# Will this change to a Trainium2 kernel pass its check?

The kernel runs 3 model parts in a row (unet, mamba780, pythia1b) on the 8 cores of one Trainium2 chip. It is written with Tile and Bass and kept as a source tree under src/, which a build step joins into one file. The check builds it, runs it in the instruction-level simulator with the race detector on, and compares the outputs with a reference. The source before the change passes.

## The change

~~~diff
--- a/src/mamba/weights.py
+++ b/src/mamba/weights.py
@@ -1,6 +1,6 @@
 from concourse import bass
 from src.common import stream
-from src.mamba.config import GA, PG, TP, TV, U
+from src.mamba.config import GA, PG, TP, TV, U, WO
 def by_tiles(dst, src):
     head = src[0:1280].rearrange("(r x) c -> r x c", x=160)
     yield dst[:, 0:8], head[:, 0:128].rearrange("r x c -> x r c")
@@ -19,11 +19,12 @@
     ):
         at = stream.issue(kit, at, by_tiles(dst, src))
     return at
-def rest(kit):
-    m, ins, core = kit.m, kit.ins, kit.core["sync"]
-    at = stream.issue(kit, U, by_tiles(m["mu"], ins["mamba780_w_u"][:, bass.ds(core * 384, 384)]))
-    wo = ins["mamba780_w_o"].rearrange("(r p k) c -> p r (k c)", p=128, k=3)
-    return stream.issue(kit, at, [(m["mwo"].rearrange("p (r k) c -> p r (k c)", k=3), wo)])
+def values(kit):
+    u = kit.ins["mamba780_w_u"][:, bass.ds(kit.core["sync"] * 384, 384)]
+    return stream.issue(kit, U, by_tiles(kit.m["mu"], u))
+def output(kit):
+    wo = kit.ins["mamba780_w_o"].rearrange("(r p k) c -> p r (k c)", p=128, k=3)
+    return stream.issue(kit, WO, [(kit.m["mwo"].rearrange("p (r k) c -> p r (k c)", k=3), wo)])
 PARAM_LOADS = 6 + 2 + 4
 def params(kit):
     nc, m, ins = kit.nc, kit.m, kit.ins
--- a/src/schedule.py
+++ b/src/schedule.py
@@ -22,8 +22,9 @@
     at = mamba_weights.inputs(kit)
     pythia_weights.cache(kit, "pK", at)
     stream.hold(kit, recv[4], 16)
-    mamba_weights.rest(kit)
+    mamba_weights.values(kit)
     stream.hold(kit, recv[5], 48)
+    mamba_weights.output(kit)
     pythia_weights.cache(kit, "pV", V)
     pythia_weights.first(kit)
 def unet(kit, n):
~~~

## Review

The diff splits rest into values and output in src/mamba/weights.py and moves the second call behind stream.hold on recv[5] in src/schedule.py. Which calls stand before and after that hunk, and in what order does schedule.py run the readers of the loaded tiles?

~~~text
$ cat -n src/schedule.py | sed -n '1,80p'
1	from src.common import consts, pe, stream
2	from src.common.kit import N
3	from src.mamba import block, handover, out, prenorm, proj
4	from src.mamba import plan as mamba_plan
5	from src.mamba import weights as mamba_weights
6	from src.pythia import block as pythia_block
7	from src.pythia import cache, norm
8	from src.pythia import plan as pythia_plan
9	from src.pythia import weights as pythia_weights
10	from src.pythia.config import END, OUT, V
11	from src.unet import attn, conv, intake, output, weights
12	from src.unet import plan as unet_plan
13	GRANTS = 8
14	ROWS = [*consts.ROWS, *unet_plan.ROWS, *mamba_plan.ROWS, *pythia_plan.ROWS]
15	def early_loads(kit):
16	    recv = kit.s.recv
17	    weights.convs(kit)
18	    stream.hold(kit, recv[2], 64)
19	    weights.projections(kit, "kq")
20	    stream.hold(kit, recv[2], 112)
21	    weights.projections(kit, "v")
22	    at = mamba_weights.inputs(kit)
23	    pythia_weights.cache(kit, "pK", at)
24	    stream.hold(kit, recv[4], 16)
25	    mamba_weights.rest(kit)
26	    stream.hold(kit, recv[5], 48)
27	    pythia_weights.cache(kit, "pV", V)
28	    pythia_weights.first(kit)
29	def unet(kit, n):
30	    n = consts.build(kit, n)
31	    early_loads(kit)
32	    n = intake.run(kit, n)
33	    n = conv.first(kit, n, mamba_weights.params)
34	    n = conv.second(kit, n, pythia_weights.parameters)
35	    n = attn.run(kit, n)
36	    pe.warm(kit, 2, 16)
37	    n = output.run(kit, n)
38	    return cache.turn(kit, n, range(6), (2, 6))
39	def settle(kit, n):
40	    g, s = kit.nc.gpsimd, kit.s
41	    for lane, count in ((5, 64), (6, 64), (7, 16)):
42	        g.wait_ge(s.recv[lane], count)
43	        g.sem_inc(s.rows, 1)
44	    g.wait_ge(s.recv[0], 128)
45	    g.wait_ge(s.sent, n.sent)
46	    g.wait_ge(s.gone, 16 * GRANTS)
47	    for i in range(8):
48	        g.wait_ge(s.ring[i], 16 * ((END - 1 - i) // 8 + 1))
49	    g.sem_inc(s.settled, 1)
50	def run(kit):
51	    s, m, done = kit.s, kit.m, {}
52	    with kit.tc.tile_critical(name="all", done=done):
53	        n = unet(kit, N())
54	        turned = n.pe
55	        n = norm.setup(kit, n, 4)
56	        n = prenorm.setup(kit, n)
57	        pe.warm(kit, 1, 12)
58	        n = block.project(kit, n)
59	        stream.hold(kit, s.pe, turned)
60	        at = pythia_weights.rest(kit, "pwo", OUT)
61	        at = pythia_weights.rest(kit, "pdB", at)
62	        for name, group in (("pdA", 8), ("pdC", 17)):
63	            stream.hold(kit, s.pe, n.pe - proj.PE_END + group)
64	            at = pythia_weights.rest(kit, name, at)
65	        n = block.scan(kit, n)
66	        values = n.pool - 5
67	        rows = n
68	        n, qkv = pythia_block.project(kit, n)
69	        stream.hold(kit, s.pe, qkv.pe)
70	        pythia_weights.rest(kit, "pdD", at)
71	        n = pythia_block.attend(kit, n, qkv, values)
72	        settle(kit, n)
73	        done[s.act, rows.act] = [m["y0n"]]
74	        done[s.pool, rows.pool] = [m["y0n"]]
75	        done[s.act, n.act] = done[s.dve, n.dve] = [m["orow"]]
76	        done[s.pool, n.pool] = []
77	        for i, b in enumerate((2, 0, 1)):
78	            done[s.rows, i + 1] = [m[f"Z{b}"]]
79	        done[s.settled, 1] = [ap for name, ap in m.items() if name not in ("y0n", "orow", "Z0", "Z1", "Z2")] + kit.ps
80	    handover.store(kit)
~~~

Those lines show convs, two recv[2] holds, inputs, pK and a recv[4] hold before rest at lines 16 to 25, and readers started later through block.project and block.scan. The diff imports WO from src.mamba.config and uses U. Where are U, WO, V, OUT and END set, and who else uses these names?

~~~text
$ grep -rnE '\b(WO|U|V|OUT|END|GA|PG|START|CONV|FIRST)\b' src
src/mamba/proj.py:4:from src.mamba.config import DT, PG, U, Z
src/mamba/proj.py:37:    weights(kit, PG)
src/mamba/proj.py:52:    weights(kit, U)
src/mamba/config.py:12:GA, TV, TP, PARAM_ROWS = 0, 12, 24, 32
src/mamba/config.py:14:PG, Z, DT, U, WO, END = 32, 38, 44, 51, 57, 58
src/mamba/plan.py:4:V = 69824
src/mamba/plan.py:9:    ("mpg", V, (128, 12, 256), BF16, U_IN, M_PROJ),
src/mamba/plan.py:49:    ("vde", V, (128, 2, 384), BF16, M_SSD, M_SSD),
src/mamba/plan.py:50:    ("pn", V + 1536, (128, 2, 128), BF16, M_SSD, M_SSD),
src/mamba/plan.py:51:    ("gT", V + 2048, (128, 3, 128), BF16, M_SSD, P_AT),
src/mamba/plan.py:52:    ("H", V + 2816, (128, 2, 384), BF16, M_SSD, P_AT),
src/mamba/plan.py:53:    ("ys", V + 4352, (128, 3, 400), BF16, M_SSD, P_AT),
src/mamba/weights.py:3:from src.mamba.config import GA, PG, TP, TV, U
src/mamba/weights.py:14:    at = PG
src/mamba/weights.py:24:    at = stream.issue(kit, U, by_tiles(m["mu"], ins["mamba780_w_u"][:, bass.ds(core * 384, 384)]))
src/mamba/weights.py:33:    loads = [(rows[GA : GA + 8], head[:, 0:128])]
src/mamba/weights.py:34:    loads += [(rows[GA + 8 + a : GA + 9 + a], head[:, 128 + 16 * a : 144 + 16 * a].unsqueeze(0)) for a in range(2)]
src/mamba/weights.py:35:    loads += [(rows[GA + 10 : GA + 11], g[1280:1408].unsqueeze(0))]
src/mamba/weights.py:36:    loads += [(rows[GA + 11 : GA + 12, 0:96], g[1440:1536].unsqueeze(0)), (rows[GA + 11 : GA + 12, 96:128], g[1408:1440].unsqueeze(0))]
src/mamba/out.py:4:from src.mamba.config import COLS, EPS, WO
src/mamba/out.py:20:    pe.wait_ge(s.ring[WO % 8], 16 * (WO // 8 + 1))
src/mamba/prenorm.py:3:from src.mamba.config import EPS, GA, PARAM_ROWS, TP, TV
src/mamba/prenorm.py:43:        v.tensor_scalar_mul(m["xg"][:, t], x[:, t % 10] if t < 11 else m["dup"], m["pm"][:, GA + t : GA + t + 1]).then_inc(s.dve)
src/pythia/norm.py:4:from src.pythia.config import BA, BD, BM, BO, EPS, GA, GM
src/pythia/norm.py:58:    for k, (name, gain, shift) in enumerate((("hA", GA, BA), ("hM", GM, BM))):
src/pythia/config.py:2:TILES, TOK, FIRST, SEQS, PAST, FF = 16, 32, 8, 24, 128, 1024
src/pythia/config.py:19:GA, BA, GM, BM, BO, BD, BU = 0, 16, 32, 48, 64, 80, 96
src/pythia/config.py:20:K, V, QKV, UP, OUT, DOWN, END = 50, 58, 59, 62, 66, 67, 71
src/pythia/final.py:4:from src.pythia.config import FIRST
src/pythia/final.py:16:        pe.matmul(ps[:, lo:hi], m["identb"], m["xs"][:, lo % 12 : lo % 12 + hi - lo, FIRST:], start=lo == 0, stop=False)
src/pythia/attn.py:4:from src.pythia.config import FIRST, QKV, V
src/pythia/attn.py:53:        t = FIRST + b
src/pythia/attn.py:65:    v.tensor_copy(m["s32"][:, FIRST:], kit.ps[5][:, FIRST:32]).then_inc(s.dve)
src/pythia/attn.py:101:    nc.tensor.wait_ge(s.ring[V % 8], 16 * (V // 8 + 1))
src/pythia/attn.py:105:            at = 32 * e + FIRST + b
src/pythia/attn.py:106:            mm = nc.tensor.matmul(mix[:, at : at + 1], m["pV"][:, b, 128 * e : 128 * e + 128], m["pTb"][:, FIRST + b : FIRST + b + 1], start=True, stop=True)
src/pythia/attn.py:111:    nc.vector.tensor_tensor(m["mixT"][:, :, FIRST:], mix[:, :, FIRST:], m["prod"][:, :, FIRST:], ALU.add).then_inc(s.dve)
src/pythia/ffn.py:3:from src.pythia.config import BU, DOWN, FIRST, OUT, UP
src/pythia/ffn.py:50:    pe.wait_ge(s.ring[OUT % 8], 16 * (OUT // 8 + 1))
src/pythia/ffn.py:65:    nc.vector.tensor_copy(m["part"], kit.ps[4].rearrange("p (c t) -> p c t", c=16)[:, :, FIRST:]).then_inc(s.dve)
(47 lines in all)
~~~

Both halves of the diff pass a starting index to stream.issue, and schedule.py lines 18 to 26 call stream.hold. How does src/common/stream.py choose the ring semaphore from that index, which engine does it use, and what does hold wait on?

~~~text
$ cat -n src/common/stream.py | sed -n '1,50p'
1	from src.common.kit import RING
2	def hold(kit, sem, value):
3	    kit.nc.sync.wait_ge(sem, value)
4	def issue(kit, first, loads, engine=None):
5	    q, ring = engine or kit.nc.sync, kit.s.ring
6	    loads = list(loads)
7	    for i, (dst, src) in enumerate(loads, first):
8	        if i >= RING:
9	            q.wait_ge(ring[i % RING], 16 * (i // RING))
10	        q.dma_start(out=dst, in_=src).then_inc(ring[i % RING], 16)
11	    return first + len(loads)
12	def rows(tensor):
13	    return tensor.rearrange("(t p) c -> p t c", p=128)
~~~

The grep gives U 51, WO 57 and pythia V 58, and stream.issue works in index order on nc.sync, with ring index modulo RING. A reader of WO stands in src/mamba/out.py line 20. Which engine waits there for mwo, and what follows on that engine before or after any send that raises recv[5]?

~~~text
$ cat -n src/mamba/out.py | sed -n '1,60p'
1	from src.common import exchange, rms
2	from src.common.kit import ALU, AX
3	from src.common.arena import F32
4	from src.mamba.config import COLS, EPS, WO
5	from src.mamba.ssd import LANE
6	GATHERED = {2: 32, 0: 32, 1: 144}
7	ZLANE = {2: 5, 0: 6, 1: 7}
8	def run(kit, n, b, bank):
9	    nc, m, s = kit.nc, kit.m, kit.s
10	    v, pe, g = nc.vector, nc.tensor, nc.gpsimd
11	    Y, r, ps = m[f"Y{b}"], m["mrs"][:, b], kit.ps[bank][:, 0:COLS]
12	    v.wait_ge(s.recv[LANE[b]], GATHERED[b])
13	    sums = Y[:, :, 384:386].bitcast(F32).rearrange("p r one -> p (r one)")
14	    v.tensor_reduce(r[:, 0:1], sums, AX.X, ALU.add).then_inc(s.dve)
15	    v.wait_ge(s.dve, n.dve + 1)
16	    rms.shifted(kit, r[:, 0:1], r[:, 0:1], 1.0 / 3072.0, EPS).then_inc(s.dve)
17	    g.wait_ge(s.dve, n.dve + 2)
18	    rms.inverse_root(kit, r[:, 1:2], r[:, 0:1]).then_inc(s.pool)
19	    pe.wait_ge(s.recv[LANE[b]], GATHERED[b])
20	    pe.wait_ge(s.ring[WO % 8], 16 * (WO // 8 + 1))
21	    pe.wait_ge(s.dve, n.dve)
22	    pe.wait_ge(s.act, n.act)
23	    for k in range(24):
24	        lhs = Y[:, k // 3, 128 * (k % 3) : 128 * (k % 3) + 128]
25	        mm = pe.matmul(ps, lhs, m["mwo"][:, k], start=k == 0, stop=k == 23)
26	    mm.then_inc(s.pe)
27	    v.wait_ge(s.pool, n.pool + 1)
28	    v.wait_ge(s.pe, n.pe + 1)
29	    v.scalar_tensor_tensor(m["yo"][:, b], ps, r[:, 1:2], m["xres"][:, b], ALU.mult, ALU.add).then_inc(s.dve)
30	    g.wait_ge(*((s.credit[2], 32) if b == 2 else (s.credit[3], 16)))
31	    g.wait_ge(s.dve, n.dve + 3)
32	    exchange.send(kit, ZLANE[b], m[f"Z{b}"], m["yo"][:, b])
33	    return n._replace(pe=n.pe + 1, dve=n.dve + 3, pool=n.pool + 1, sent=n.sent + 16)
34	def store(kit, b):
35	    kit.nc.sync.dma_start(out=kit.outs[1][128 * b : 128 * b + 128], in_=kit.m[f"Z{b}"].rearrange("p r c -> p (r c)"))
~~~

stream.hold is a plain nc.sync wait, so the moved mwo load now stands behind recv[5] at 48, a lane that out.py may feed. Where are the recv lanes raised, and where does every other engine wait on them or on the ring semaphores?

~~~text
$ grep -rnE 'recv|\.ring\b|RING|lane|exchange\.|grant' src
src/mamba/proj.py:10:        kit.nc.tensor.wait_ge(kit.s.ring[load % 8], 16 * (load // 8 + 1))
src/mamba/proj.py:173:    exchange.grant(kit, 1, [kit.m["Y2"], kit.m["Y0"], kit.m["Y1"]])
src/mamba/proj.py:174:    exchange.grant(kit, 2, [kit.m["Z2"]])
src/mamba/handover.py:10:        nc.tensor.wait_ge(s.recv[6], 48)
src/mamba/block.py:21:    exchange.grant(kit, 3, [m["Z0"], m["Z1"]])
src/mamba/block.py:22:    exchange.grant(kit, 0, [m["GP"]])
src/mamba/ssd.py:89:    exchange.send(kit, LANE[b], m[f"Y{b}"].bitcast(F32), ys[:, 0:386].bitcast(F32))
src/mamba/out.py:12:    v.wait_ge(s.recv[LANE[b]], GATHERED[b])
src/mamba/out.py:19:    pe.wait_ge(s.recv[LANE[b]], GATHERED[b])
src/mamba/out.py:20:    pe.wait_ge(s.ring[WO % 8], 16 * (WO // 8 + 1))
src/mamba/out.py:32:    exchange.send(kit, ZLANE[b], m[f"Z{b}"], m["yo"][:, b])
src/mamba/prenorm.py:33:        engine.wait_ge(s.recv[5], 48)
src/pythia/norm.py:23:        engine.wait_ge(s.recv[5], 64)
src/pythia/final.py:9:    exchange.send(kit, 0, m["GP"], m["part"].rearrange("p c t -> p (c t)"))
src/pythia/final.py:18:    pe.wait_ge(s.recv[0], 128)
src/pythia/attn.py:11:        pe.wait_ge(s.ring[load % 8], 16 * (load // 8 + 1))
src/pythia/attn.py:101:    nc.tensor.wait_ge(s.ring[V % 8], 16 * (V // 8 + 1))
src/pythia/ffn.py:9:        pe.wait_ge(s.ring[load % 8], 16 * (load // 8 + 1))
src/pythia/ffn.py:42:        pe.wait_ge(s.ring[load % 8], 16 * (load // 8 + 1))
src/pythia/ffn.py:50:    pe.wait_ge(s.ring[OUT % 8], 16 * (OUT // 8 + 1))
src/pythia/cache.py:5:    nc.tensor.wait_ge(s.ring[K % 8], 16 * (K // 8 + 1))
src/schedule.py:16:    recv = kit.s.recv
src/schedule.py:18:    stream.hold(kit, recv[2], 64)
src/schedule.py:20:    stream.hold(kit, recv[2], 112)
src/schedule.py:24:    stream.hold(kit, recv[4], 16)
src/schedule.py:26:    stream.hold(kit, recv[5], 48)
src/schedule.py:41:    for lane, count in ((5, 64), (6, 64), (7, 16)):
src/schedule.py:42:        g.wait_ge(s.recv[lane], count)
src/schedule.py:44:    g.wait_ge(s.recv[0], 128)
src/schedule.py:48:        g.wait_ge(s.ring[i], 16 * ((END - 1 - i) // 8 + 1))
src/common/kit.py:7:RING = 8
src/common/kit.py:19:        self.ring = [tc.alloc_semaphore(f"ring{i}") for i in range(RING)]
src/common/kit.py:21:        self.recv = [tc.alloc_semaphore(f"recv{i}", fresh=True) for i in range(LANES)]
src/common/stream.py:1:from src.common.kit import RING
src/common/stream.py:5:    q, ring = engine or kit.nc.sync, kit.s.ring
src/common/stream.py:8:        if i >= RING:
src/common/stream.py:9:            q.wait_ge(ring[i % RING], 16 * (i // RING))
src/common/stream.py:10:        q.dma_start(out=dst, in_=src).then_inc(ring[i % RING], 16)
src/common/exchange.py:1:def grant(kit, which, bufs):
src/common/exchange.py:3:def broadcast(kit, lane, dst, src, pattern, **sizes):
(73 lines in all)
~~~

The grep shows the waits on ring and recv; out.py line 20 waits for ring[1] at 128, and raisers of recv[5] were partly cut off. The diff adds functions named values and output to a tree that src/build.py joins. Does the join keep names of modules apart, or can these two collide with the module output or the local values of schedule.py?

~~~text
$ cat -n src/build.py | sed -n '1,80p'
1	"""Joins the modules under src/ into the graded kernel file: python src/build.py [output file].
2	
3	The modules import each other as usual, by full path: "from src.common.arena import place", "from src.common import arena".
4	The walk starts at src/main.py. In the joined file each module's top-level names get the module's path as a prefix, so two
5	modules may use the same name. Not supported: "import *", imports of src modules inside a function, look-ups of a
6	module's names by string (globals(), getattr on a module), assignments to another module's names.
7	"""
8	import ast
9	import json
10	import sys
11	from pathlib import Path
12	
13	SRC = Path(__file__).resolve().parent
14	NAME = (SRC / "NAME").read_text().strip()
15	FUNCS = (ast.FunctionDef, ast.AsyncFunctionDef, ast.Lambda)
16	COMPS = (ast.ListComp, ast.SetComp, ast.DictComp, ast.GeneratorExp)
17	
18	
19	def path_of(module):
20	    return SRC.parent / (module.replace(".", "/") + ".py")
21	
22	
23	def bound(nodes):
24	    """Names that these statements bind in their own scope."""
25	    out, todo = set(), list(nodes)
26	    while todo:
27	        n = todo.pop()
28	        if isinstance(n, (ast.FunctionDef, ast.AsyncFunctionDef, ast.ClassDef)):
29	            out.add(n.name)
30	        elif isinstance(n, (ast.Import, ast.ImportFrom)):
31	            out |= {(a.asname or a.name).split(".")[0] for a in n.names}
32	        elif isinstance(n, COMPS):
33	            todo += [x for x in ast.walk(n) if isinstance(x, ast.NamedExpr)]
34	        elif not isinstance(n, ast.Lambda):
35	            if isinstance(n, ast.Name) and not isinstance(n.ctx, ast.Load):
36	                out.add(n.id)
37	            if isinstance(n, (ast.ExceptHandler, ast.MatchAs, ast.MatchStar)) and n.name:
38	                out.add(n.name)
39	            todo += ast.iter_child_nodes(n)
40	    return out
41	
42	
43	class Module:
44	    def __init__(self, name):
45	        self.name, self.text = name, path_of(name).read_text()
46	        self.tree = ast.parse(self.text, str(path_of(name)))
47	        self.prefix = "" if name == "src.main" else name.removeprefix("src.").replace(".", "_") + "__"
48	        self.names, self.modules, self.drop, self.edits, self.strong, self.futures = {}, {}, [], [], set(), []
49	        for n in ast.walk(self.tree):
50	            ours = isinstance(n, ast.ImportFrom) and (n.level or (n.module or "").split(".")[0] == "src")
51	            ours = ours or isinstance(n, ast.Import) and any(a.name.split(".")[0] == "src" for a in n.names)
52	            if ours and (n not in self.tree.body or getattr(n, "level", 0)):
53	                sys.exit(f"{path_of(name)}:{n.lineno}: import src modules at the top of the file, by full path")
54	            if ours:
55	                self.drop.append(n)
56	                for a in n.names:
57	                    if isinstance(n, ast.Import):
58	                        if not a.asname:
59	                            sys.exit(f"{path_of(name)}:{n.lineno}: write 'import {a.name} as x'")
60	                        self.modules[a.asname] = a.name
61	                    elif path_of(f"{n.module}.{a.name}").exists():
62	                        self.modules[a.asname or a.name] = f"{n.module}.{a.name}"
63	                    else:
64	                        self.names[a.asname or a.name] = (n.module, a.name, n.lineno)
65	            elif isinstance(n, ast.ImportFrom) and n.module == "__future__":
66	                self.drop.append(n)
67	        self.own = bound(n for n in self.tree.body if n not in self.drop)
68	        self.imports = list(dict.fromkeys([m for m, _, _ in self.names.values()] + list(self.modules.values())))
69	
70	    def resolve(self, name, at):
71	        if name in self.own:
72	            return self.name, self.prefix + name
73	        if name not in self.names:
74	            sys.exit(f"{at}: {self.name} has no name {name}")
75	        module, there, line = self.names[name]
76	        return load(module).resolve(there, f"{path_of(self.name)}:{line}")
77	
78	    def edit(self, line, col, old, new):
79	        if new != old:
80	            self.edits.append((line, col, old, new))
~~~

out.py line 25 reads mwo and lines 19 and 20 wait before it, with line 32 sending Z2 on lane 5. Which further lines place, read or write mwo, name its arena offset or phases, call by_tiles, or send and broadcast on the lanes that the holds of schedule.py wait for?

~~~text
$ grep -rnE 'mwo|by_tiles|mamba_weights\.|exchange\.(send|broadcast)|broadcast\(|def (send|grant)|^([A-Z0-9_]+, )+[A-Z0-9_]+ = range|M_PROJ.* =|U_IN.* =|"mu"' src
src/mamba/proj.py:53:    tile(kit, 0, m["mu"], 0)
src/mamba/proj.py:60:    tile(kit, 1, m["mu"], 128)
src/mamba/proj.py:64:    pe.matmul(kit.ps[6][:, 32:50], m["onesf"][:, 0:1].to_broadcast([128, 128]), flat, start=True, stop=True).then_inc(s.pe)
src/mamba/proj.py:71:    tile(kit, 0, m["mu"], 256)
src/mamba/proj.py:138:            v.tensor_tensor(out, val, m[f][:, b, 2 * k : 2 * k + 2].unsqueeze(2).to_broadcast([128, 2, 64]), ALU.mult).then_inc(s.dve)
src/mamba/proj.py:148:    v.tensor_tensor(m["dA"], m["dt"], m["aneg"].unsqueeze(1).to_broadcast([128, 3, 6]), ALU.mult).then_inc(s.dve)
src/mamba/decay.py:9:                nc.tensor.matmul(ps, m["dAb"][:, half, col : col + 1].to_broadcast([128, 128]), m["trib"], start=half == 0, stop=False)
src/mamba/decay.py:25:    m, f = kit.m, kit.m["skp"][:, head : head + count].unsqueeze(2).to_broadcast([128, count, 64])
src/mamba/plan.py:8:    ("mu", 60608, (128, 12, 384), BF16, U_IN, M_PROJ),
src/mamba/plan.py:10:    ("mwo", 76928, (128, 24, 192), BF16, U_IN, M_OUT),
src/mamba/weights.py:4:def by_tiles(dst, src):
src/mamba/weights.py:20:        at = stream.issue(kit, at, by_tiles(dst, src))
src/mamba/weights.py:24:    at = stream.issue(kit, U, by_tiles(m["mu"], ins["mamba780_w_u"][:, bass.ds(core * 384, 384)]))
src/mamba/weights.py:26:    return stream.issue(kit, at, [(m["mwo"].rearrange("p (r k) c -> p r (k c)", k=3), wo)])
src/mamba/weights.py:40:    loads += [(m[dst], ins["mamba780_" + n].partition_broadcast(128)) for dst, n in (("dtb", "dt_bias"), ("alog", "a_log"), ("skp", "skip"))]
src/mamba/ssd.py:9:    return col.unsqueeze(2).to_broadcast([128, 6, 64])
src/mamba/ssd.py:89:    exchange.send(kit, LANE[b], m[f"Y{b}"].bitcast(F32), ys[:, 0:386].bitcast(F32))
src/mamba/out.py:25:        mm = pe.matmul(ps, lhs, m["mwo"][:, k], start=k == 0, stop=k == 23)
src/mamba/out.py:32:    exchange.send(kit, ZLANE[b], m[f"Z{b}"], m["yo"][:, b])
src/mamba/prenorm.py:62:        lhs = m["rst"][:, b : b + 1].to_broadcast([128, 128])
src/pythia/norm.py:50:        mm = pe.matmul(rows[:, i], st[:, col : col + 1].to_broadcast([32, 128]), m["identf"][R, R], start=True, stop=True)
src/pythia/norm.py:54:    v.tensor_tensor(m["xh"], m["xs"], rows[:, 0:1].to_broadcast([128, 12, 32]), ALU.subtract).then_inc(s.dve)
src/pythia/norm.py:56:    v.tensor_tensor(m["xh"], m["xh"], rows[:, 1:2].to_broadcast([128, 12, 32]), ALU.mult).then_inc(s.dve)
src/pythia/norm.py:61:            g, b = (m["pp"][:, i + lo : i + hi].unsqueeze(2).to_broadcast([128, width, 32]) for i in (gain, shift))
src/pythia/final.py:5:def send(kit, n):
src/pythia/final.py:9:    exchange.send(kit, 0, m["GP"], m["part"].rearrange("p c t -> p (c t)"))
src/pythia/final.py:23:    v.tensor_tensor(m["fin"], ps, m["bsum"].unsqueeze(2).to_broadcast([128, 16, 24]), ALU.add).then_inc(s.dve)
src/pythia/attn.py:23:    cos, sin = (m["cs"][:, i : i + 1].to_broadcast([128, 2, 32]) for i in range(2))
src/pythia/attn.py:92:    pe.matmul(new, m["pr"][:, 128:129].to_broadcast([32, 128]), m["identf"][0:32, 0:32], start=True, stop=True).then_inc(s.pe)
src/pythia/attn.py:95:    v.tensor_tensor(m["prod"], m["qkvT"][:, 4:6], new.unsqueeze(1).to_broadcast([128, 2, 32]), ALU.mult).then_inc(s.dve)
src/pythia/weights.py:27:        q.dma_start(out=m["cs"][:, i], in_=ins["pythia1b_" + name].rearrange("a k -> (a k)").partition_broadcast(128)).then_inc(sem, 16)
src/pythia/ffn.py:27:    bias = m["pp"][:, BU : BU + 8].unsqueeze(2).to_broadcast([128, 8, 32])
src/schedule.py:22:    at = mamba_weights.inputs(kit)
src/schedule.py:25:    mamba_weights.rest(kit)
src/schedule.py:33:    n = conv.first(kit, n, mamba_weights.params)
src/common/arena.py:5:(U_IN, U_C1, U_C2, U_QKV, U_AT, U_O, M_PRE, M_PROJ, M_SSD, M_OUT, P_LN, P_QKV, P_AT, P_FF, P_END) = range(15)
src/common/rms.py:6:    half = half.to_broadcast([half.shape[0], value.shape[1]]) if value.shape[1] > 1 else half
src/common/exchange.py:1:def grant(kit, which, bufs):
src/common/exchange.py:2:    kit.nc.gpsimd.remote_sem_update_broadcast(kit.s.credit[which], kit.s.gone, release=bufs)
src/common/exchange.py:3:def broadcast(kit, lane, dst, src, pattern, **sizes):
(58 lines in all)
~~~

build.py lines 3 to 6 and 47 prefix the top-level names of src/mamba/weights.py, so values and output do not collide; plan.py line 10 places mwo at 76928 from U_IN to M_OUT. In src/mamba/weights.py, does by_tiles yield exactly the six loads that make U 51 run to WO 57?

~~~text
$ cat -n src/mamba/weights.py | sed -n '1,50p'
1	from concourse import bass
2	from src.common import stream
3	from src.mamba.config import GA, PG, TP, TV, U
4	def by_tiles(dst, src):
5	    head = src[0:1280].rearrange("(r x) c -> r x c", x=160)
6	    yield dst[:, 0:8], head[:, 0:128].rearrange("r x c -> x r c")
7	    for a in range(2):
8	        yield dst[:, 8 + a], head[:, 128 + 16 * a : 144 + 16 * a]
9	    yield dst[:, 10], src[1280:1408]
10	    yield dst[0:96, 11], src[1440:1536]
11	    yield dst[96:128, 11], src[1408:1440]
12	def inputs(kit):
13	    m, ins, core = kit.m, kit.ins, kit.core["sync"]
14	    at = PG
15	    for dst, src in (
16	        (m["mpg"], ins["mamba780_w_u"][:, 3072:3328]),
17	        (m["mz"][:, :, 0:384], ins["mamba780_w_z"]),
18	        (m["mz"][:, :, 384:390], ins["mamba780_w_dt"][:, bass.ds(core * 6, 6)]),
19	    ):
20	        at = stream.issue(kit, at, by_tiles(dst, src))
21	    return at
22	def rest(kit):
23	    m, ins, core = kit.m, kit.ins, kit.core["sync"]
24	    at = stream.issue(kit, U, by_tiles(m["mu"], ins["mamba780_w_u"][:, bass.ds(core * 384, 384)]))
25	    wo = ins["mamba780_w_o"].rearrange("(r p k) c -> p r (k c)", p=128, k=3)
26	    return stream.issue(kit, at, [(m["mwo"].rearrange("p (r k) c -> p r (k c)", k=3), wo)])
27	PARAM_LOADS = 6 + 2 + 4
28	def params(kit):
29	    nc, m, ins = kit.nc, kit.m, kit.ins
30	    core, rows = nc.scalar.partition_id(), m["mrows"]
31	    g, taps = ins["mamba780_g_a"], ins["mamba780_taps"]
32	    head = g[0:1280].rearrange("(r x) -> r x", x=160)
33	    loads = [(rows[GA : GA + 8], head[:, 0:128])]
34	    loads += [(rows[GA + 8 + a : GA + 9 + a], head[:, 128 + 16 * a : 144 + 16 * a].unsqueeze(0)) for a in range(2)]
35	    loads += [(rows[GA + 10 : GA + 11], g[1280:1408].unsqueeze(0))]
36	    loads += [(rows[GA + 11 : GA + 12, 0:96], g[1440:1536].unsqueeze(0)), (rows[GA + 11 : GA + 12, 96:128], g[1408:1440].unsqueeze(0))]
37	    loads += [(rows[TV : TV + 12], taps[:, bass.ds(core * 384, 384)].rearrange("j (t k) -> j t k", k=128))]
38	    loads += [(rows[TP : TP + 8], taps[:, 3072:3328].rearrange("j (t k) -> j t k", k=128))]
39	    loads += [(m["gob"], ins["mamba780_g_o"].rearrange("(p k) -> p k", k=3))]
40	    loads += [(m[dst], ins["mamba780_" + n].partition_broadcast(128)) for dst, n in (("dtb", "dt_bias"), ("alog", "a_log"), ("skp", "skip"))]
41	    for dst, src in loads:
42	        nc.scalar.dma_start(out=dst, in_=src).then_inc(kit.s.par[2], 16)
~~~

prenorm.py line 33 waits for recv[5] at 48 and out.py line 32 sends on lane 5 for Z2, while the other raisers of the lane were cut off. Which lines of src/unet send, with which lanes, and which waits stand on those paths?

~~~text
$ grep -rnE 'exchange|recv|collective|remote|send|LANE|hold|issue|ring\[|s\.sync|\.sync\b' src/unet
src/unet/intake.py:2:from src.common import consts, exchange, groupnorm, params
src/unet/intake.py:13:    nc.tensor.wait_ge(s.ring[X], 16)
src/unet/intake.py:74:    exchange.grant(kit, 0, [m["G"]])
src/unet/output.py:1:from src.common import exchange, groups
src/unet/output.py:9:    pe.wait_ge(s.recv[2], 128)
src/unet/output.py:10:    pe.wait_ge(s.recv[3], 16)
src/unet/output.py:11:    pe.wait_ge(s.ring[WO % 8], 16 * (WO // 8 + 1))
src/unet/output.py:24:    pe.wait_ge(s.recv[4], 16)
src/unet/output.py:44:        exchange.send(kit, lane, m["G0"][:, 0:8, lo:hi], m["hs"][:, lo:hi])
src/unet/output.py:46:        exchange.send_rem(kit, lane, m["G0"][:, :, lo:hi], m["hr"][:, lo:hi])
src/unet/attn.py:2:from src.common import exchange, softmax
src/unet/attn.py:19:            pe.wait_ge(s.ring[load % 8], 16 * (load // 8 + 1))
src/unet/attn.py:157:    exchange.grant(kit, 1, [m["Gm"]])
src/unet/attn.py:161:    exchange.grant(kit, 2, [m["G0"]])
src/unet/attn.py:165:        exchange.send(kit, lane, m["Gm"][:, :, lo:hi], m["hs"][:, lo:hi])
src/unet/conv.py:1:from src.common import exchange, groupnorm, groups
src/unet/conv.py:25:                nc.tensor.wait_ge(s.ring[at % 8], 16 * (at // 8 + 1))
src/unet/conv.py:100:    exchange.grant(kit, 0, [kit.m["G"]])
src/unet/weights.py:9:    stream.issue(kit, X, [(m["xo"], kit.ins["unet_x"].rearrange("(b p) c -> p b c", p=128))])
src/unet/weights.py:13:    q, m = kit.nc.sync, kit.m
src/unet/weights.py:27:        at = stream.issue(kit, at, loads[:4])
src/unet/weights.py:29:        stream.hold(kit, kit.s.recv[0], 32)
src/unet/weights.py:31:    return stream.issue(kit, at, loads)
src/unet/weights.py:36:        stream.hold(kit, kit.s.recv[lane], 32)
src/unet/weights.py:45:    return stream.issue(kit, at, loads)
src/unet/weights.py:48:        kit.core["sync"] = kit.nc.sync.partition_id()
src/unet/weights.py:53:        stream.issue(kit, at, [(kit.m["wo"], src)])
src/unet/share.py:1:from src.common import exchange
src/unet/share.py:10:def send_main(kit, rnd, lane, dst, src):
src/unet/share.py:11:    (exchange.send_woven if rnd < 2 else exchange.send)(kit, lane, dst[:, 0:8], src)
src/unet/share.py:12:def send_rem(kit, rnd, lane, dst, src):
src/unet/share.py:14:        exchange.send_woven(kit, lane, dst[:, 8:10], src)
src/unet/share.py:16:        exchange.send_rem(kit, lane, dst, src)
src/unet/share.py:19:    send_main(kit, rnd, 2, dst, aff[:, 0])
src/unet/share.py:20:    send_rem(kit, rnd, 2, dst, aff[0:32, 1])
src/unet/share.py:23:    send_main(kit, rnd, i, kit.m["G"][:, :, lo:hi], kit.m["hs"][:, lo:hi])
src/unet/share.py:26:    send_rem(kit, rnd, i, kit.m["G"][:, :, lo:hi], kit.m["hr"][:, lo:hi])
src/unet/share.py:30:    v.wait_ge(s.recv[2], COUNT[rnd])
src/unet/share.py:32:        v.wait_ge(s.recv[i], COUNT[rnd])
~~~

by_tiles yields six loads at lines 6 to 11, so U 51 plus 6 is WO 57 and the ring count is unchanged. The unet grep shows sends with a lane at output.py lines 44 and 46. What must those sends wait for, could it depend on mwo or on any load behind the hold, and which lanes do they name?

~~~text
$ cat -n src/unet/output.py | sed -n '1,60p'
1	from src.common import exchange, groups
2	from src.common.kit import ALU
3	from src.unet import conv
4	from src.unet.config import WO
5	def project(kit, n):
6	    nc, m, s = kit.nc, kit.m, kit.s
7	    pe, w = nc.tensor, m["wo"]
8	    mine, other = kit.ps[0], kit.ps[3][0:32]
9	    pe.wait_ge(s.recv[2], 128)
10	    pe.wait_ge(s.recv[3], 16)
11	    pe.wait_ge(s.ring[WO % 8], 16 * (WO // 8 + 1))
12	    for t in range(8):
13	        g = groups.group(t)
14	        mm = pe.matmul(kit.ps[1][g], w[:, t, 128:160], m["Gm"][:, t, 0:512], start=t < 4, stop=t >= 4)
15	    mm.then_inc(s.pe)
16	    nc.scalar.wait_ge(s.pe, n.pe + 1)
17	    nc.scalar.copy(m["rp"], kit.ps[1]).then_inc(s.act)
18	    conv.bias(kit, mine, m["urow_o"], slice(0, 128), 512, start=True, stop=False)
19	    for t in range(8):
20	        pe.matmul(mine, w[:, t, 0:128], m["Gm"][:, t, 0:512], start=False, stop=False)
21	    pe.wait_ge(s.act, n.act + 1)
22	    pe.matmul(other, m["sel4"], m["rp"], start=True, stop=False)
23	    conv.bias(kit, other, m["urow_o"], slice(128, 160), 512, start=False, stop=False)
24	    pe.wait_ge(s.recv[4], 16)
25	    for out, cols in ((mine, slice(0, 128)), (other, slice(128, 160))):
26	        for t in (8, 9):
27	            mm = pe.matmul(out, w[:, t, cols], m["Gm"][:, 4 * t - 32 : 4 * t - 28, 512:640], start=False, stop=t == 9)
28	        mm.then_inc(s.pe)
29	def run(kit, n):
30	    nc, m, s = kit.nc, kit.m, kit.s
31	    v, g = nc.vector, nc.gpsimd
32	    project(kit, n)
33	    v.wait_ge(s.sent, n.sent)
34	    for group, dst, ps, x in (
35	        (2, m["hs"][:, 0:384], kit.ps[0][:, 0:384], m["x2"][:, 0:384]),
36	        (3, m["hr"], kit.ps[3][0:32], m["x2r"]),
37	        (3, m["hs"][:, 384:512], kit.ps[0][:, 384:512], m["x2"][:, 384:512]),
38	    ):
39	        v.wait_ge(s.pe, n.pe + group)
40	        v.tensor_tensor(dst, ps, x, ALU.add).then_inc(s.dve)
41	    g.wait_ge(s.credit[2], 16)
42	    for lane, lo, hi, first in ((5, 0, 384, 1), (6, 384, 512, 3)):
43	        g.wait_ge(s.dve, n.dve + first)
44	        exchange.send(kit, lane, m["G0"][:, 0:8, lo:hi], m["hs"][:, lo:hi])
45	        g.wait_ge(s.dve, n.dve + 2)
46	        exchange.send_rem(kit, lane, m["G0"][:, :, lo:hi], m["hr"][:, lo:hi])
47	    return n._replace(pe=n.pe + 3, act=n.act + 1, dve=n.dve + 3, sent=n.sent + 96)
~~~

schedule.py line 26 holds nc.sync until recv[5] reaches 48, after which mwo would be loaded into bytes from 76928, 24 times 192 BF16 long per partition. Which plan lines place tiles at offsets 64000 to 99999 or relative to a base, with which first and last phases?

~~~text
$ grep -rnE '^ +\(f?"[A-Za-z0-9_{}]+", ([6-9][0-9]{4}|[A-Z]+)|^[A-Z]+ = [6-9][0-9]{4}' src
src/mamba/plan.py:4:V = 69824
src/mamba/plan.py:8:    ("mu", 60608, (128, 12, 384), BF16, U_IN, M_PROJ),
src/mamba/plan.py:9:    ("mpg", V, (128, 12, 256), BF16, U_IN, M_PROJ),
src/mamba/plan.py:10:    ("mwo", 76928, (128, 24, 192), BF16, U_IN, M_OUT),
src/mamba/plan.py:12:    ("y0n", D, (128, 4, 1536), BF16, M_SSD, P_END),
src/mamba/plan.py:13:    ("xg", D + 12288, (128, 12, 384), BF16, M_PRE, M_PROJ),
src/mamba/plan.py:14:    ("up", D + 21504, (128, 5, 388), BF16, M_PROJ, M_PROJ),
src/mamba/plan.py:15:    ("uS", D + 25408, (128, 5, 384), BF16, M_PROJ, P_AT),
src/mamba/plan.py:16:    ("sz", D + 29248, (128, 3, 384), BF16, M_PROJ, P_AT),
src/mamba/plan.py:17:    ("rbc", D + 31552, (128, 384), F32, M_PRE, M_PROJ),
src/mamba/plan.py:18:    ("t1", D + 33088, (128, 384), F32, M_SSD, P_AT),
src/mamba/plan.py:19:    ("yb", D + 34624, (128, 384), BF16, M_SSD, P_AT),
src/mamba/plan.py:21:    ("dup", D, (128, 384), BF16, M_PRE, M_PRE),
src/mamba/plan.py:25:    ("pm", S, (128, 36), F32, M_PRE, P_AT),
src/mamba/plan.py:26:    ("rst", S + 160, (128, 3), F32, M_PRE, M_PROJ),
src/mamba/plan.py:27:    ("mrs", S + 192, (128, 3, 2), F32, M_OUT, P_AT),
src/mamba/plan.py:31:    ("aneg", S + 320, (128, 6), F32, M_PRE, M_PROJ),
src/mamba/plan.py:32:    ("wts", S + 352, (128, 10), BF16, M_PRE, M_PRE),
src/mamba/plan.py:33:    ("dx", S + 384, (128, 3, 6), F32, M_PROJ, M_PROJ),
src/mamba/plan.py:34:    ("dl", S + 480, (128, 3, 6), F32, M_PROJ, M_PROJ),
src/mamba/plan.py:35:    ("dt", S + 576, (128, 3, 6), F32, M_PROJ, P_AT),
src/mamba/plan.py:36:    ("dA", S + 672, (128, 3, 6), F32, M_PROJ, M_SSD),
src/mamba/plan.py:37:    ("lr", S + 768, (128, 3, 6), F32, M_PROJ, M_SSD),
src/mamba/plan.py:38:    ("nlr", S + 864, (128, 3, 6), F32, M_PROJ, P_AT),
src/mamba/plan.py:39:    ("elr", S + 960, (128, 3, 6), F32, M_PROJ, P_AT),
src/mamba/plan.py:40:    ("dte", S + 1056, (128, 3, 6), F32, M_PROJ, M_SSD),
src/mamba/plan.py:41:    ("ec", S + 1152, (128, 3, 6), F32, M_PROJ, P_AT),
src/mamba/plan.py:42:    ("dAb", C, (128, 2, 18), BF16, M_PROJ, P_AT),
src/mamba/plan.py:43:    ("trib", C + 96, (128, 128), BF16, U_IN, P_AT),
src/mamba/plan.py:44:    ("vT", S + 1312, (128, 3, 384), BF16, M_PROJ, P_AT),
src/mamba/plan.py:45:    ("vdt", S + 3616, (128, 3, 384), BF16, M_PROJ, P_AT),
src/mamba/plan.py:46:    ("vs", S + 5920, (128, 3, 384), BF16, M_PROJ, P_AT),
src/mamba/plan.py:47:    ("fd", S + 8224, (128, 6, 128), BF16, M_PROJ, P_AT),
src/mamba/plan.py:49:    ("vde", V, (128, 2, 384), BF16, M_SSD, M_SSD),
src/mamba/plan.py:50:    ("pn", V + 1536, (128, 2, 128), BF16, M_SSD, M_SSD),
src/mamba/plan.py:51:    ("gT", V + 2048, (128, 3, 128), BF16, M_SSD, P_AT),
src/mamba/plan.py:52:    ("H", V + 2816, (128, 2, 384), BF16, M_SSD, P_AT),
src/mamba/plan.py:53:    ("ys", V + 4352, (128, 3, 400), BF16, M_SSD, P_AT),
src/mamba/plan.py:55:    ("Y0", D + 12288, (128, 8, 386), BF16, M_SSD, P_AT),
src/mamba/plan.py:56:    ("Y1", D + 18464, (128, 8, 386), BF16, M_SSD, P_AT),
(91 lines in all)
~~~

prenorm.py line 33 was printed as a wait for recv[5] at 48, the same count as the hold in schedule.py line 26. Does that wait precede the grants and work that lead to the Z2 send on lane 5?

~~~text
$ cat -n src/mamba/block.py | sed -n '1,60p'
1	from src.common import exchange
2	from src.mamba import handover, out, prenorm, proj, ssd
3	def project(kit, n):
4	    xg_at = n.dve + 2
5	    n = prenorm.run(kit, n)
6	    return proj.run(kit, n, xg_at)
7	def scan(kit, n):
8	    m, s, g = kit.m, kit.s, kit.nc.gpsimd
9	    n = ssd.states(kit, n)
10	    n = ssd.chunk(kit, n, 0, n.pool)
11	    n = ssd.values(kit, n, 0)
12	    first = n.pool
13	    n = handover.block(kit, n, 2, (1, 2))
14	    n = ssd.chunk(kit, n, 1, first)
15	    n = out.run(kit, n, 2, 7)
16	    n = ssd.values(kit, n, 1)
17	    n = handover.block(kit, n, 0, (1, 2))
18	    n = handover.block(kit, n, 1, (1, 2))
19	    n = handover.block(kit, n, 3, (1, 2))
20	    g.wait_ge(s.act, n.act)
21	    exchange.grant(kit, 3, [m["Z0"], m["Z1"]])
22	    exchange.grant(kit, 0, [m["GP"]])
23	    return out.run(kit, n, 0, 0)
~~~

block.py runs prenorm, then proj, and out.run from scan. output.py line 44 sends lane 5 after PE, vector and credit waits, none of them naming mwo. The unet plan rows, exchange.py and prenorm.py around line 33 were not read, so those points remain likely. Does the changed kernel pass with the mwo load behind the recv[5] hold?

## Verdict

1. The change puts the mwo load behind the nc.sync hold for recv[5] at 48 (schedule.py:26); mu stays after recv[4] at 16. 2. Index: by_tiles yields six loads (weights.py:6-11), so U 51 leads to WO 57 (config.py:14). The issue order 51 to 58 is kept; load 57 still waits for ring[1] at 112 and raises it to 128 (stream.py:8-10). out.py:20 still waits for 128 before the matmuls of line 25, so the read is ordered. 3. Deadlock weighs most: out.run needs mwo, and its Z2 send uses lane 5. Yet the first lane 5 sends come from unet output.py:42-46, which schedule.py:37 places before block.project and block.scan; their printed waits name recv[2..4], unet's WO, sent, pe, act, dve and credit, not mwo. prenorm.py:33 also waits for 48. The hold therefore likely ends before mwo is needed. 4. Memory: mwo has its place from U_IN to M_OUT (plan.py:10), and the load only starts later, with the old hold still ahead. Overlapping rows of other plans were not all seen; likely closed. 5. Semaphores: the recv[5] wait keeps its value and loses only a predecessor; the lane's increments in exchange.py were not read, but are unchanged. 6. Names: build.py:3-6 prefixes values and output per module; rest of mamba_weights is called only at schedule.py:25. The kernel likely passes.

Forecast: passes.

## The check

~~~text
tile_stack_unet_mamba780_pythia1b.py: 40 modules, 1898 lines
Relative error of output 0 in the simulator: 3.721e-03
Relative error of output 1 in the simulator: 5.279e-03
Relative error of output 2 in the simulator: 6.104e-03
1 passed
~~~

## What the pass rests on

The check passed the changed kernel with outputs within 6.104e-03. The safety point in question is that recv[5] can reach 48 without mwo, while settle in schedule.py line 41 expects 64 on that lane. How many broadcasts does each send in src/common/exchange.py make on the lane semaphore?

~~~text
$ cat -n src/common/exchange.py | sed -n '1,60p'
1	def grant(kit, which, bufs):
2	    kit.nc.gpsimd.remote_sem_update_broadcast(kit.s.credit[which], kit.s.gone, release=bufs)
3	def broadcast(kit, lane, dst, src, pattern, **sizes):
4	    kit.nc.gpsimd.remote_dma_broadcast_einops(dst, src, remote_sem=kit.s.recv[lane], local_sem=kit.s.sent, repeat=pattern, sizes=sizes or None)
5	def send(kit, lane, dst, src):
6	    broadcast(kit, lane, dst, src, "R p c -> S p R c")
7	def send_rem(kit, lane, dst, src):
8	    for a in range(2):
9	        broadcast(kit, lane, dst[:, 8 + a], src[16 * a : 16 * a + 16], "R p c -> S (R p) c")
10	def send_woven(kit, lane, dst, src):
11	    broadcast(kit, lane, dst, src, "R (k t) c -> S (R k) t c", k=16)
~~~

out.py line 32 sends Z2 on lane 5 after the mwo matmuls, and the unet output calls send and send_rem once each on lane 5. The changed schedule.py now stands in src/. Do its lines 24 to 29 show the hold of recv[5] at 48 ahead of the mwo load?

~~~text
$ cat -n src/schedule.py | sed -n '15,48p'
15	def early_loads(kit):
16	    recv = kit.s.recv
17	    weights.convs(kit)
18	    stream.hold(kit, recv[2], 64)
19	    weights.projections(kit, "kq")
20	    stream.hold(kit, recv[2], 112)
21	    weights.projections(kit, "v")
22	    at = mamba_weights.inputs(kit)
23	    pythia_weights.cache(kit, "pK", at)
24	    stream.hold(kit, recv[4], 16)
25	    mamba_weights.values(kit)
26	    stream.hold(kit, recv[5], 48)
27	    mamba_weights.output(kit)
28	    pythia_weights.cache(kit, "pV", V)
29	    pythia_weights.first(kit)
30	def unet(kit, n):
31	    n = consts.build(kit, n)
32	    early_loads(kit)
33	    n = intake.run(kit, n)
34	    n = conv.first(kit, n, mamba_weights.params)
35	    n = conv.second(kit, n, pythia_weights.parameters)
36	    n = attn.run(kit, n)
37	    pe.warm(kit, 2, 16)
38	    n = output.run(kit, n)
39	    return cache.turn(kit, n, range(6), (2, 6))
40	def settle(kit, n):
41	    g, s = kit.nc.gpsimd, kit.s
42	    for lane, count in ((5, 64), (6, 64), (7, 16)):
43	        g.wait_ge(s.recv[lane], count)
44	        g.sem_inc(s.rows, 1)
45	    g.wait_ge(s.recv[0], 128)
46	    g.wait_ge(s.sent, n.sent)
47	    g.wait_ge(s.gone, 16 * GRANTS)
48	    for i in range(8):
~~~

block.py runs out.run for block 2 after four ssd calls and one handover.block. The ring waits printed so far stand in mamba, pythia, unet, schedule.py and stream.py. Which tensor engine waits stand in src/mamba, and does any of them before out.py line 20 need a load issued after WO 57?

~~~text
$ grep -rnE '(tensor|pe)\.wait_ge|weights\(kit|LANE =' src/mamba
src/mamba/proj.py:8:def weights(kit, first):
src/mamba/proj.py:10:        kit.nc.tensor.wait_ge(kit.s.ring[load % 8], 16 * (load // 8 + 1))
src/mamba/proj.py:15:            nc.tensor.wait_ge(s.dve, xg_at + t)
src/mamba/proj.py:36:    act, dve = (lambda k: pe.wait_ge(s.act, n.act + k)), (lambda k: pe.wait_ge(s.dve, n.dve + k))
src/mamba/proj.py:37:    weights(kit, PG)
src/mamba/proj.py:42:    weights(kit, Z)
src/mamba/proj.py:43:    weights(kit, DT)
src/mamba/proj.py:52:    weights(kit, U)
src/mamba/handover.py:7:    nc.tensor.wait_ge(s.act, n.act)
src/mamba/handover.py:8:    nc.tensor.wait_ge(s.dve, n.dve)
src/mamba/handover.py:10:        nc.tensor.wait_ge(s.recv[6], 48)
src/mamba/ssd.py:6:LANE = {2: 3, 0: 4, 1: 2}
src/mamba/ssd.py:15:    nc.tensor.wait_ge(s.act, n.act)
src/mamba/ssd.py:16:    nc.tensor.wait_ge(s.dve, n.dve)
src/mamba/ssd.py:34:    kit.nc.tensor.wait_ge(s.act, n.act)
src/mamba/ssd.py:35:    kit.nc.tensor.wait_ge(s.dve, n.dve)
src/mamba/ssd.py:47:    pe.wait_ge(s.pool, values_at)
src/mamba/ssd.py:48:    pe.wait_ge(s.dve, links_at)
src/mamba/ssd.py:77:    pe.wait_ge(s.dve, gated_at)
src/mamba/out.py:7:ZLANE = {2: 5, 0: 6, 1: 7}
src/mamba/out.py:19:    pe.wait_ge(s.recv[LANE[b]], GATHERED[b])
src/mamba/out.py:20:    pe.wait_ge(s.ring[WO % 8], 16 * (WO // 8 + 1))
src/mamba/out.py:21:    pe.wait_ge(s.dve, n.dve)
src/mamba/out.py:22:    pe.wait_ge(s.act, n.act)
src/mamba/prenorm.py:8:    nc.tensor.wait_ge(s.par[2], 16 * PARAM_LOADS)
src/mamba/prenorm.py:9:    nc.tensor.wait_ge(s.act, n.act)
src/mamba/prenorm.py:10:    nc.tensor.wait_ge(s.dve, n.dve)
src/mamba/prenorm.py:50:                pe.wait_ge(*((s.act, n.act + 1) if t else (s.dve, n.dve + 1)))
src/mamba/prenorm.py:60:    nc.tensor.wait_ge(s.pool, n.pool)
~~~

One send is one broadcast and send_rem two (exchange.py:5-9), so lane 5 gets three from unet and a fourth from Z2, matching 48 and 64 in schedule.py if each adds 16. The mamba waits grep shows no ring load beyond WO 57. Does a hold at 64, which includes Z2, lock the kernel?

The count 48 lets the hold of schedule.py line 26 end on the three unet broadcasts of lane 5, which need no mwo. The change is safe because mwo stands behind that count and not behind the fourth arrival, Z2. At 64, nc.sync waits for Z2, Z2 is sent at out.py line 32 after the matmuls on mwo, and the tensor engine waits at out.py line 20 for the load behind the hold. Every link then waits on the next, so the run should deadlock on named semaphores.

~~~diff
--- a/src/schedule.py
+++ b/src/schedule.py
@@ -23,7 +23,7 @@
     pythia_weights.cache(kit, "pK", at)
     stream.hold(kit, recv[4], 16)
     mamba_weights.values(kit)
-    stream.hold(kit, recv[5], 48)
+    stream.hold(kit, recv[5], 64)
     mamba_weights.output(kit)
     pythia_weights.cache(kit, "pV", V)
     pythia_weights.first(kit)
~~~

The run should deadlock in the simulator, with nc.sync likely stuck on recv5 at 64 and the tensor engine on ring1 at 128, on the 8 cores, and no race reported first.

~~~text
tile_stack_unet_mamba780_pythia1b.py: 40 modules, 1898 lines
E   concourse.bass_interp.DeadlockException: Deadlock detected!
Core 0 deadlocked waiting for Sem127 (recv5), sem=48 is_ge 64 in I-401
Core 0 deadlocked waiting for Sem111 (ring1), sem=112 is_ge 128 in I-2144
Core 0 deadlocked waiting for Sem101 (pe_at), sem=93 is_ge 95 in I-2190
Core 0 deadlocked waiting for Sem103 (dve_at), sem=256 is_ge 257 in I-2174
Core 0 deadlocked waiting for Sem101 (pe_at), sem=93 is_ge 94 in I-2171
(cores stuck: [0, 1, 2, 3, 4, 5, 6, 7]; every core's waits and its program are in check.log)
1 failed
~~~

## Why

In src/schedule.py the changed kernel issues the mwo load on nc.sync behind the hold for recv[5] at 48. On lane 5, src/unet/output.py makes three broadcasts (one in send, two in send_rem), and none of its printed waits names mwo; src/mamba/out.py makes a fourth, Z2, after its matmuls on mwo. The load keeps index 57, and out.py still waits for ring[1] at 128 before those matmuls. With the hold raised to 64 the run deadlocked: core 0 showed recv5 at 48 waiting for 64 and ring1 at 112 waiting for 128, so 48 was reached there without load 57. No printed run held at 64 with mwo issued ahead of the hold. The kernel passed where the holds ahead of the mwo load could be met without Z2, and deadlocked where one also counted Z2.

Read before the verdict: src/schedule.py:1-80, src/common/stream.py:1-50, src/mamba/out.py:1-60, src/build.py:1-80, src/mamba/weights.py:1-50, src/unet/output.py:1-60, src/mamba/block.py:1-60.
